# Will this change to a Trainium2 kernel pass its check?

The kernel runs 3 model parts in a row (switch, bloom560, glmedge) on the 8 cores of one Trainium2 chip. It is written with Tile and Bass and kept as a source tree under src/, which a build step joins into one file. The check builds it, runs it in the instruction-level simulator with the race detector on, and compares the outputs with a reference. The source before the change passes.

## The change

~~~diff
--- a/src/common/linear.py
+++ b/src/common/linear.py
@@ -17,11 +17,11 @@
         product(ps, part)
         each(ps, part)
         at += width
-def spread(env, out, row, engines):
+def spread(env, out, row, engines, bank="low"):
     width = row.shape[-1] // len(engines)
     for n, on in enumerate(engines):
         part = slice(n * width, (n + 1) * width)
-        ps = env.ps("low", [P, width], F32)
+        ps = env.ps(bank, [P, width], F32)
         accumulate(env, ps[:], [(env.consts.ones[0:1, :], row[:, part])])
         evacuate(env, out[:, part], ps[:], on)
 def evacuate(env, out, in_, on, scale=None, bias=None):
--- a/src/schedule.py
+++ b/src/schedule.py
@@ -44,14 +44,14 @@
     sw_inputs.load_tokens(env, t)
     sw_inputs.load_weights(env, t, "qk")
     sw_inputs.load_gates(env, t)
-    sent = sw_qkv.norm(env, t, lambda: sw_qkv.gained_weights(env, t, "q", env.nc.vector))
+    sent = sw_qkv.norm(env, t)
     sw_inputs.load_tables(env, t, sent, lambda: sw_inputs.load_weights(env, t, "v", sent))
-    sw_qkv.gained_weights(env, t, "k", env.nc.vector)
+    sw_qkv.gained_weights(env, t, "qk", env.nc.vector)
     busiest = sw_route.Busiest(env, t)
     busiest.masks()
+    sw_inputs.load_own(env, t, sw_qkv.first_half(env, t))
     t["gm"] = env.sb("sw_gm")
-    spread(env, t["gm"], t["gm_row"], ("act", "act"))
-    sw_inputs.load_own(env, t, sw_qkv.first_half(env, t))
+    spread(env, t["gm"], t["gm_row"], ("act", "act"), "mid")
     late = env.vec.load(LATE, "v_late_rows")
     env.w.open("start")
     env.consts.rest()
--- a/src/switch/qkv.py
+++ b/src/switch/qkv.py
@@ -4,7 +4,7 @@
 from src.common.norms import inverse_root, sum_squares
 from src.common.transpose import transpose_blocks
 from src.switch.config import D, EPS, KD
-def norm(env, t, beside):
+def norm(env, t):
     nc, scales, scaled, flipped = env.nc, {}, {}, {}
     def squares(g):
         ss = scales[g] = env.sb("sw_ss")
@@ -29,13 +29,11 @@
     copy(0), copy(1)
     inverse_root(env, scales[1][:], scales[1][:], 1.0 / D, EPS)
     keep_warm(env, 2, "half")
-    beside()
     scale(2), scale(3)
     flip(2), flip(3)
     copy(2)
     last = copy(3)
     t["swap"].run(*(t["swap"].to_peer(tile(i), tile(i), t["ht"][i // 2][:, :, :, :]) for i in range(4)))
-    keep_warm(env, 6, "half")
     return last
 def gained_weights(env, t, names, on):
     ga = bcast(t["g_a"][:], 64)
~~~

## Review

Starting from the diff alone: the hunk in src/schedule.py moves the spread of gm_row after first_half, changes its bank, and alters the gained_weights call. What does the surrounding order in src/schedule.py look like, before and after these lines?

~~~text
$ cat -n src/schedule.py | sed -n '1,80p'
1	from src.bloom import attend as bl_attend
2	from src.bloom import inputs as bl_inputs
3	from src.bloom import mlp as bl_mlp
4	from src.bloom import norm as bl_norm
5	from src.bloom import output as bl_output
6	from src.bloom import project as bl_project
7	from src.bloom import qkv as bl_qkv
8	from src.bloom.plan import BL_SLOTS
9	from src.common.env import Env
10	from src.common.linear import keep_warm, spread
11	from src.common.plan import COMMON_SLOTS, attention_slots
12	from src.common.vectors import LATE
13	from src.glm import down as gl_down
14	from src.glm import hidden as gl_hidden
15	from src.glm import inputs as gl_inputs
16	from src.glm import output as gl_output
17	from src.glm import prep as gl_prep
18	from src.glm.plan import GL_SLOTS
19	from src.switch import attend as sw_attend
20	from src.switch import combine as sw_combine
21	from src.switch import inputs as sw_inputs
22	from src.switch import project as sw_project
23	from src.switch import qkv as sw_qkv
24	from src.switch import route as sw_route
25	from src.switch.config import BIAS_A, BIAS_B
26	from src.switch.plan import SW_SLOTS
27	ORDER = ["sw.norm", "sw.qkv", "sw.attn", "sw.proj", "sw.combine", "bl.norm", "bl.qkv", "bl.attn", "bl.proj", "bl.hot",
28	         "bl.cold", "gl.hidden", "gl.down", "bl.last", "gl.out"]
29	def run(tc, ins, outs):
30	    slots = COMMON_SLOTS + SW_SLOTS + BL_SLOTS + GL_SLOTS + attention_slots("sw") + attention_slots("bl")
31	    env = Env(tc, ins, outs, slots, ORDER, sw_inputs.SW_LOADS + bl_inputs.BL_LOADS + gl_inputs.GL_LOADS)
32	    with tc.manual_schedule():
33	        switch(env)
34	        bloom(env)
35	        glm(env)
36	    env.close()
37	def switch(env):
38	    t, b = env.t, env.b
39	    env.enter("sw.norm")
40	    env.find_core()
41	    sw_inputs.load_gain(env, t)
42	    sw_attend.open_swap(env, t)
43	    env.consts.first()
44	    sw_inputs.load_tokens(env, t)
45	    sw_inputs.load_weights(env, t, "qk")
46	    sw_inputs.load_gates(env, t)
47	    sent = sw_qkv.norm(env, t, lambda: sw_qkv.gained_weights(env, t, "q", env.nc.vector))
48	    sw_inputs.load_tables(env, t, sent, lambda: sw_inputs.load_weights(env, t, "v", sent))
49	    sw_qkv.gained_weights(env, t, "k", env.nc.vector)
50	    busiest = sw_route.Busiest(env, t)
51	    busiest.masks()
52	    t["gm"] = env.sb("sw_gm")
53	    spread(env, t["gm"], t["gm_row"], ("act", "act"))
54	    sw_inputs.load_own(env, t, sw_qkv.first_half(env, t))
55	    late = env.vec.load(LATE, "v_late_rows")
56	    env.w.open("start")
57	    env.consts.rest()
58	    sw_attend.prepare(env, t)
59	    sw_qkv.gained_weights(env, t, "v", env.nc.gpsimd)
60	    sw_inputs.spread_table(env.nc.gpsimd, t["bias_b"], BIAS_B)
61	    env.consts.places()
62	    bl_inputs.clear_folded(env, b)
63	    bl_inputs.load_norm(env, b)
64	    env.enter("sw.qkv")
65	    q, q_b, q_a = sw_qkv.second_half(env, t, lambda: sw_inputs.spread_table(env.nc.vector, t["bias_a"], BIAS_A))
66	    bl_inputs.load_slope(env, b)
67	    env.w.small_loads()
68	    env.consts.orders()
69	    sw_inputs.share_wo(env, t)
70	    env.enter("sw.attn")
71	    t["v"] = env.sb("sw_v")
72	    v = sw_qkv.values(env, t)
73	    sw_attend.attend(env, t, [lambda: (q(), v[0]()), lambda: (q_b(), v[1]()), lambda: (q_a(), v[2]())], busiest.by_core)
74	    sw_attend.swap(env, t)
75	    env.enter("sw.proj")
76	    sw_inputs.share_b(env, t)
77	    keep_warm(env, 2, "low")
78	    busiest.packed()
79	    keep_warm(env, 2, "half")
80	    busiest.rounds()
~~~

src/schedule.py lines 47 to 54 show that the q gains move from inside norm to after load_tables and that the gm spread moves behind first_half. From the diff's src/switch/qkv.py hunks: what do norm, gained_weights, first_half and second_half allocate, and on which banks?

~~~text
$ cat -n src/switch/qkv.py | sed -n '1,80p'
1	import concourse.bass as bass
2	from src.common.kinds import ALU, F32, P, bcast
3	from src.common.linear import accumulate, evacuate, keep_warm
4	from src.common.norms import inverse_root, sum_squares
5	from src.common.transpose import transpose_blocks
6	from src.switch.config import D, EPS, KD
7	def norm(env, t, beside):
8	    nc, scales, scaled, flipped = env.nc, {}, {}, {}
9	    def squares(g):
10	        ss = scales[g] = env.sb("sw_ss")
11	        for i in (0, 1):
12	            sum_squares(env, ss[:, i:i + 1], t["x"][2 * g + i][:], env.sb("sw_sq")[:], on="act" if i else "dve")
13	    def scale(i):
14	        xs = scaled[i] = env.sb("sw_xs")
15	        nc.vector.tensor_scalar(out=xs[:], in0=t["x"][i][:], scalar1=scales[i // 2][:, i % 2:i % 2 + 1], scalar2=None, op0=ALU.mult)
16	    def flip(i):
17	        flipped[i] = transpose_blocks(env, "low" if i % 2 else "mid", scaled.pop(i), KD, step=KD)
18	    def copy(i):
19	        tiles = t["ht"][i // 2][:].rearrange("p (a two) k t -> p a two (k t)", two=2)
20	        return nc.vector.tensor_copy(out=tiles[:, i % 2, bass.ds(env.half, 1), :], in_=flipped.pop(i)[:].rearrange("p k t -> p (k t)").unsqueeze(1))
21	    def tile(i):
22	        return lambda rank: t["ht"][i // 2][:, i % 2 * 2 + rank % 2, :, :].rearrange("p k t -> p (k t)")
23	    keep_warm(env, 7, "half")
24	    squares(0)
25	    inverse_root(env, scales[0][:], scales[0][:], 1.0 / D, EPS)
26	    scale(0), scale(1)
27	    flip(0), flip(1)
28	    squares(1)
29	    copy(0), copy(1)
30	    inverse_root(env, scales[1][:], scales[1][:], 1.0 / D, EPS)
31	    keep_warm(env, 2, "half")
32	    beside()
33	    scale(2), scale(3)
34	    flip(2), flip(3)
35	    copy(2)
36	    last = copy(3)
37	    t["swap"].run(*(t["swap"].to_peer(tile(i), tile(i), t["ht"][i // 2][:, :, :, :]) for i in range(4)))
38	    keep_warm(env, 6, "half")
39	    return last
40	def gained_weights(env, t, names, on):
41	    ga = bcast(t["g_a"][:], 64)
42	    for name in names:
43	        raw = t["raw_" + name]
44	        w = t["w" + name] = env.sb("sw_w" + name)
45	        on.tensor_tensor(out=w[:, :, 0:64], in0=raw[:, :, bass.ds(env.half * 64, 64)], in1=ga, op=ALU.mult)
46	        on.tensor_tensor(out=w[:, :, 64:128], in0=raw[:, :, 128:192], in1=ga, op=ALU.mult)
47	def backwards(ap):
48	    return ap.rearrange("p (n t) -> p n t", t=P)[:, :, ::-1]
49	def product(env, t, name, n, bank):
50	    return accumulate(env, bank.rearrange("p (i t) -> p i t", i=4), (
51	        (t["w" + name][:, k, :], t["ht"][n][:, :, k, :]) for k in range(KD)))[0]
52	def first_half(env, t):
53	    t["q_ps"], t["k_ps"] = env.ps("lows", [P, 1024], F32), [env.ps("half", [P, 512], F32) for _ in range(2)]
54	    first = product(env, t, "q", 0, t["q_ps"][:, 0:512])
55	    product(env, t, "k", 0, t["k_ps"][0][:])
56	    return first
57	def second_half(env, t, beside):
58	    t["k"] = [env.sb(f"sw_k{n}") for n in range(2)]
59	    tiles = t["q_ps"][:].rearrange("p (n t) -> p n t", t=P)
60	    def copy_q(n, on):
61	        evacuate(env, backwards(t["q"][n][0:64, :]), tiles[0:64, n * 4:n * 4 + 4], on, scale=0.125)
62	    def copy_b():
63	        evacuate(env, backwards(t["qb"][64:128, :]), tiles[64:128, bass.ds(env.half * 4, 4), :], "dve", scale=0.125)
64	    copy_q(0, "dve")
65	    beside()
66	    evacuate(env, t["k"][0][:], t["k_ps"][0][:], "act")
67	    product(env, t, "k", 1, t["k_ps"][1][:])
68	    evacuate(env, t["k"][1][:], t["k_ps"][1][:], "act")
69	    return lambda: product(env, t, "q", 1, t["q_ps"][:, 512:1024]), copy_b, lambda: copy_q(1, "act")
70	def values(env, t):
71	    banks = {}
72	    def products(*tiles):
73	        for j in tiles:
74	            if j % 4 == 0:
75	                banks[j // 4] = env.ps("mid", [P, 4, P], F32)
76	            accumulate(env, banks[j // 4][:, j % 4, :], ((t["ht"][j // 4][:, j % 4, k, :], t["wv"][:, k, :]) for k in range(KD)))
77	    def copy(n):
78	        evacuate(env, t["v"][:, 4 * n:4 * n + 4, :], banks[n][:], "act")
79	    return [lambda: products(0, 1), lambda: (products(2, 3), copy(0)), lambda: (products(4, 5, 6, 7), copy(1))]
~~~

src/switch/qkv.py lines 10 to 56: norm takes sw_ss, sw_sq, sw_xs, flips on low and mid; first_half holds lows and two half tiles. Open hazards: moved sw_wq memory, mid reuse by gm, DMA waits on sent, load_own order. From schedule.py lines 48 and 54: what do load_tables and load_own in src/switch/inputs.py do with sent and the first product?

~~~text
$ cat -n src/switch/inputs.py | sed -n '1,80p'
1	from src.common.kinds import P, rows
2	from src.common.order import PLACES, after
3	from src.common.stream import Load, matrix
4	from src.switch.config import BIAS_A, BIAS_B, D, EXPERTS, ROW, TILES
5	SW_LOADS = [
6	    Load("sw_gate", "start", matrix("switch_w_gate", 0)),
7	    Load("sw_up", "start", matrix("switch_w_up", 0)),
8	    Load("sw_down", "start", matrix("switch_w_down", 0), (0, 4)),
9	    Load("sw_down", "sw.proj", matrix("switch_w_down", 0), (4, 8)),
10	    Load("sw_down", "experts", matrix("switch_w_down", 0), (8, 12)),
11	]
12	def load_gain(env, t):
13	    t["g_a"] = env.sb("sw_ga")
14	    with env.nc.allow_non_contiguous_dma("a gain, six numbers a partition"):
15	        env.nc.scalar.dma_start(out=t["g_a"][:], in_=env.ins["switch_g_a"][:].rearrange("(p k) -> p k", p=P))
16	def load_tokens(env, t):
17	    t["x"] = [env.sb("sw_x") for _ in range(TILES // 2)]
18	    for i, x in enumerate(t["x"]):
19	        env.nc.sync.dma_start(out=x[:], in_=rows(env.ins["switch_x"], env.half * (P * D) + 2 * i * P * D, [[D, P], [1, D]]))
20	def load_weights(env, t, names, behind=None):
21	    for name in names:
22	        raw = t["raw_" + name] = env.sb("sw_raw_w")
23	        env.w.group([raw], [(raw[:], env.ins["switch_w_" + name][:, :].rearrange("(p k) c -> p k c", p=P))], behind)
24	def load_tables(env, t, behind, between):
25	    t["bias_a"], t["bias_b"] = env.sb("sw_bias_a"), env.sb("sw_bias_b")
26	    bias = env.ins["switch_pos_bias"]
27	    for table, at, width in ((t["bias_a"], env.half * ROW, BIAS_A), (t["bias_b"], 2 * ROW + 512 - env.half * 512, BIAS_B)):
28	        load = env.nc.sync.dma_start(out=table[0:64, :], in_=rows(bias, at, [[1, 64], [1, width + 64]]))
29	        after(env, load, behind)
30	        if table is t["bias_a"]:
31	            between()
32	def spread_table(on, table, width):
33	    on.tensor_copy(out=table[64:P, 0:width], in_=table[0:64, 64:64 + width])
34	def load_own(env, t, behind):
35	    ins, t["own"] = env.ins, env.sb("sw_own")
36	    head, pair, w_o, mine = 64 * D, 3 * 64 * D, ins["switch_w_o"], t["wo"][0]
37	    env.w.group([mine], [dma for i in range(2) for dma in (
38	        (mine[:, 1, i, :], rows(w_o, env.half * (2 * pair) + i * pair + head, [[D, P], [1, D]])),
39	        (mine[0:64, 0, i, :], rows(w_o, env.half * (2 * pair) + i * pair, [[D, 64], [1, D]])))], behind)
40	    env.w.group([t["own"]], own_rows(env, "switch_x", D, t["own"]))
41	def own_rows(env, name, width, tile):
42	    return [(tile[part, :], rows(env.ins[name], env.pid * (P * width) + parity * width, [[2 * width, P // 2], [1, width]]))
43	            for parity, part in PLACES]
44	def load_gates(env, t):
45	    t["gates"], t["gown"], t["gm_row"] = (env.sb("sw_" + n) for n in ("gates", "gown", "gm_row"))
46	    env.w.group([t["gates"], t["gown"], t["gm_row"]], [
47	        (t["gates"][:], env.ins["switch_gates"][:, :].rearrange("(p n) e -> p n e", p=P)),
48	        *own_rows(env, "switch_gates", EXPERTS, t["gown"]), (t["gm_row"][:], rows(env.ins["switch_g_m"], 0, [[D, 1], [1, D]]))])
49	def share_wo(env, t):
50	    mine, theirs = t["wo"]
51	    t["swap"].run(*(t["swap"].to_peer(*(wo[parts, h, :, :].rearrange("p i d -> p (i d)") for wo in (theirs, mine)))
52	                    for h, parts in ((1, slice(0, P)), (0, slice(0, 64)))))
53	def share_b(env, t):
54	    for wo in t["wo"]:
55	        env.nc.scalar.copy(out=wo[64:P, 0, :, :], in_=wo[64:P, 1, :, :])
~~~

Also from the diff: the slots behind the names in src/switch/qkv.py lines 10 to 54 and schedule.py line 52 decide the memory hazard. Where are sw_gm, sw_wq, sw_wk, sw_xs, sw_sq, sw_ss and the banks low, lows, mid and half declared or used?

~~~text
$ grep -rnE '"(sw_gm|sw_wq|sw_wk|sw_w|sw_xs|sw_sq|sw_ss|lows|low|mid|half|sw_raw[a-z_]*)"' src
src/bloom/norm.py:33:    flipped = [turn_blocks(env, bank, xh[:, k:NEW], KQ // 2, KQ, env.consts.natural) for bank, k in (("mid", 0), ("low", KQ // 2))]
src/bloom/norm.py:44:    flipped = [transpose_blocks(env, bank, xh[:, half * 512:(half + 1) * 512], KD // 2) for half, bank in ((0, "mid"), (1, "low"))]
src/bloom/inputs.py:41:    ps = env.ps("low", [P, 4], F32)
src/bloom/mlp.py:17:    bank = env.ps("low" if b["turn"] % 2 else "mid", [P, out.shape[1], HALF], F32)
src/bloom/project.py:13:    b["proj_ps"] = [env.ps(bank, [P, part.stop - part.start], F32) for bank, part in zip(("mid", "low", "mid"), PIECES)]
src/bloom/attend.py:37:    steps = [Step([unit(i, 0), unit(i, 1)], flip(i), made[group_of(i)], bank="wide" if i in ORDER[6:] else "low") for i in ORDER]
src/bloom/qkv.py:25:        self.ps = {(name, n): env.ps(bank, [P, 512], F32)[:] for n in range(2) for name, bank in (("q", "low"), ("k", "half"))}
src/bloom/qkv.py:26:        self.vs = [env.ps("mid", [P, 4, P], F32) for _ in range(2)]
src/switch/experts.py:9:RING = ["mid", "low", "mid", "low"]
src/switch/experts.py:125:    banks = [env.ps(bank, [P, HALF_D], F32) for bank in ("mid", "low")]
src/switch/inputs.py:22:        raw = t["raw_" + name] = env.sb("sw_raw_w")
src/switch/route.py:19:        nc, t, ps = self.nc, self.t, self.env.ps("mid", [P, 2, EXPERTS], F32)
src/switch/route.py:27:        nc, t, ps = self.nc, self.t, self.env.ps("mid", [P, EXPERTS], F32)
src/switch/route.py:33:        nc, t, row = self.nc, self.t, self.env.ps("mid", [P, P], F32)
src/switch/route.py:53:    turned = env.ps("low", [P, P], BF16)
src/switch/route.py:65:    flipped = env.ps("low", [P, STACK, P], BF16)
src/switch/route.py:75:    nc, had, ps = env.nc, env.sb("sw_had"), env.ps("low", [P, EXPERTS], F32)
src/switch/project.py:7:    t["proj_ps"] = [env.ps(bank, [P, THIRD], F32) for bank in ("mid", "low", "mid")]
src/switch/project.py:37:    t["x2_parts"] = [env.sb(f"sw_x2_{n}") for n in ("high", "low")]
src/switch/plan.py:5:    Slot("sw_sq", (D,), "sw.norm", "sw.norm", bufs=2),
src/switch/plan.py:6:    Slot("sw_ss", (2,), "sw.norm", "sw.norm", "f32", bufs=2),
src/switch/plan.py:7:    Slot("sw_xs", (D,), "sw.norm", "sw.norm", bufs=4),
src/switch/plan.py:9:    Slot("sw_raw_w", (KD, 192), "sw.norm", "sw.attn", bufs=3),
src/switch/plan.py:11:    Slot("sw_wq", (KD, 128), "sw.norm", "sw.attn"),
src/switch/plan.py:12:    Slot("sw_wk", (KD, 128), "sw.norm", "sw.qkv"),
src/switch/plan.py:24:    Slot("sw_gm", (D,), "sw.norm", "sw.proj"),
src/switch/plan.py:31:    *(Slot(f"sw_x2_{n}", (D,), "sw.proj", "sw.combine") for n in ("high", "low")),
src/switch/attend.py:41:    steps = [Step([unit(head, i)], flip(head, i), groups[(i >= 4) + (i == 7)], "AB"[head], "wide" if i == 7 else "low")
src/switch/combine.py:12:        banks = [env.ps("low" if n == 1 and j else "half", [P, THIRD], F32)[:] for j in range(STACK)]
src/switch/combine.py:32:                pick(env, t, t["out"], part, [env.ps(bank, [P, THIRD], F32)[:] for bank in ("mid", "low")])
src/switch/qkv.py:10:        ss = scales[g] = env.sb("sw_ss")
src/switch/qkv.py:12:            sum_squares(env, ss[:, i:i + 1], t["x"][2 * g + i][:], env.sb("sw_sq")[:], on="act" if i else "dve")
src/switch/qkv.py:14:        xs = scaled[i] = env.sb("sw_xs")
src/switch/qkv.py:17:        flipped[i] = transpose_blocks(env, "low" if i % 2 else "mid", scaled.pop(i), KD, step=KD)
src/switch/qkv.py:23:    keep_warm(env, 7, "half")
src/switch/qkv.py:31:    keep_warm(env, 2, "half")
src/switch/qkv.py:38:    keep_warm(env, 6, "half")
src/switch/qkv.py:44:        w = t["w" + name] = env.sb("sw_w" + name)
src/switch/qkv.py:53:    t["q_ps"], t["k_ps"] = env.ps("lows", [P, 1024], F32), [env.ps("half", [P, 512], F32) for _ in range(2)]
src/switch/qkv.py:75:                banks[j // 4] = env.ps("mid", [P, 4, P], F32)
(56 lines in all)
~~~

The slots sw_sq, sw_ss and sw_xs end in sw.norm (src/switch/plan.py lines 5 to 7), sw_wq, sw_wk and sw_gm begin there; load_own orders its wo group behind the first product. From env.sb and env.ps in the diff: where are these defined, and where are the bank tags lows and low set up?

~~~text
$ grep -rnE 'def (sb|ps|enter|load|group|after|keep_warm)|lows|low\b|\bmid\b|\bhalf=|wide|Arena|arena' src/common
src/common/arena.py:7:BANKS = {"wide": (0, 2, 2), "half": (2, 1, 2), "mid": (4, 1, 2), "low": (6, 1, 2), "lows": (6, 2, 1)}
src/common/arena.py:38:class Arena:
src/common/arena.py:43:        self.pool = env.stack.enter_context(env.tc.tile_pool(name="arena", bufs=1))
src/common/arena.py:46:    def enter(self, stage):
src/common/arena.py:49:    def sbuf(self, name):
src/common/arena.py:58:    def psum(self, name, shape, dtype):
src/common/stream.py:25:    def group(self, tiles, dmas, behind=None, queue="sync"):
src/common/order.py:7:def after(env, late, early, sync=True, why="order by hand"):
src/common/plan.py:1:from src.common.arena import Slot
src/common/vectors.py:11:    def load(self, batch, rows_slot):
src/common/vectors.py:20:        ps = env.ps("low", [P, P], BF16)
src/common/env.py:3:from src.common.arena import Arena
src/common/env.py:11:        self.arena = Arena(self, slots, order)
src/common/env.py:20:    def enter(self, stage):
src/common/env.py:21:        self.arena.enter(stage)
src/common/env.py:37:    def sb(self, name):
src/common/env.py:38:        return self.arena.sbuf(name)
src/common/env.py:39:    def ps(self, name, shape, dtype):
src/common/env.py:40:        return self.arena.psum(name, shape, dtype)
src/common/linear.py:7:def keep_warm(env, turns, bank="mid"):
src/common/linear.py:16:        ps = env.ps("low" if n % 2 else "mid", [P, width], F32)
src/common/linear.py:24:        ps = env.ps("low", [P, width], F32)
src/common/attention.py:16:    def __init__(self, parts: dict, bank="low"):
src/common/attention.py:19:    def __init__(self, units, flip: Callable, group: Group, part="", bank="low"):
src/common/attention.py:27:    def sb(self, name):
src/common/attention.py:33:        ps = self.s_ps[i] = self.env.ps("wide", [P, 1024], F32)
src/common/attention.py:57:                ps = self.env.ps("mid", [P, 8, P], BF16)
~~~

src/common/arena.py line 7 gives low banks 6 and 7 singly, lows both of them, mid banks 4 and 5, half banks 2 and 3. How do sbuf and psum in this file assign addresses?

~~~text
$ cat -n src/common/arena.py | sed -n '1,80p'
1	from dataclasses import dataclass
2	from math import prod
3	from concourse import mybir
4	from src.common.kinds import BF16, F32, P
5	SBUF_BYTES = 212_863 // 32 * 32
6	SIZE = {"bf16": 2, "f32": 4, "i32": 4}
7	BANKS = {"wide": (0, 2, 2), "half": (2, 1, 2), "mid": (4, 1, 2), "low": (6, 1, 2), "lows": (6, 2, 1)}
8	BANK_BYTES = 2048
9	@dataclass
10	class Slot:
11	    name: str
12	    shape: tuple
13	    first: str
14	    last: str
15	    dtype: str = "bf16"
16	    bufs: int = 1
17	    parts: int = P
18	    @property
19	    def bytes(self):
20	        return -(-prod(self.shape) * SIZE[self.dtype] // 32) * 32
21	def place(slots, order):
22	    at = {stage: i for i, stage in enumerate(order)}
23	    spans = {s.name: (at[s.first], at[s.last]) for s in slots}
24	    assert len(spans) == len(slots), "two slots have one name"
25	    placed, offsets = [], {}
26	    for s in sorted(slots, key=lambda s: (spans[s.name][0] - spans[s.name][1], -s.bytes * s.bufs)):
27	        a, b = spans[s.name]
28	        taken = sorted((o, o + n) for o, n, c, d in placed if c <= b and a <= d)
29	        off = 0
30	        for lo, hi in taken:
31	            if off + s.bytes * s.bufs <= lo:
32	                break
33	            off = max(off, hi)
34	        assert off + s.bytes * s.bufs <= SBUF_BYTES, f"{s.name}: {off} + {s.bytes * s.bufs} bytes do not fit"
35	        placed.append((off, s.bytes * s.bufs, a, b))
36	        offsets[s.name] = off
37	    return offsets
38	class Arena:
39	    def __init__(self, env, slots, order):
40	        self.slots = {s.name: s for s in slots}
41	        self.offsets = place(slots, order)
42	        self.types = {"bf16": BF16, "f32": F32, "i32": mybir.dt.int32}
43	        self.pool = env.stack.enter_context(env.tc.tile_pool(name="arena", bufs=1))
44	        self.banks = env.stack.enter_context(env.tc.psum_pool(name="banks", bufs=1))
45	        self.order, self.now, self.count = list(order), 0, 0
46	    def enter(self, stage):
47	        self.now += 1
48	        assert self.order[self.now - 1] == stage, f"stage {stage} is out of order"
49	    def sbuf(self, name):
50	        s = self.slots[name]
51	        now = self.order[self.now - 1]
52	        live = self.order[self.order.index(s.first):self.order.index(s.last) + 1]
53	        assert now in live, f"{name} lives in {live}, not in {now}"
54	        self.count += 1
55	        return self.pool.tile(
56	            [s.parts, *s.shape], self.types[s.dtype], name=f"{name}_{self.count}", tag=name, bufs=s.bufs,
57	            offset=self.offsets[name])
58	    def psum(self, name, shape, dtype):
59	        first, banks, bufs = BANKS[name]
60	        self.count += 1
61	        assert prod(shape[1:]) * (4 if dtype == F32 else 2) <= banks * BANK_BYTES
62	        return self.banks.tile(
63	            shape, dtype, name=f"{name}_{self.count}", tag=name, bufs=bufs, offset=first * BANK_BYTES,
64	            padded_shape=[P, banks * BANK_BYTES // (4 if dtype == F32 else 2)] if len(shape) == 2 else None)
~~~

From the diff's src/common/linear.py hunk: on which engine does spread with act evacuate, what does accumulate return, and what does the removed keep_warm of six turns allocate?

~~~text
$ cat -n src/common/linear.py | sed -n '1,60p'
1	from src.common.kinds import ACT, ALU, F32, P
2	def accumulate(env, out, pairs, start=True, stop=True):
3	    pairs = list(pairs)
4	    mms = [env.nc.tensor.matmul(out, lhsT=lhsT, rhs=rhs, start=start and i == 0, stop=stop and i == len(pairs) - 1)
5	           for i, (lhsT, rhs) in enumerate(pairs)]
6	    return mms[0], mms[-1]
7	def keep_warm(env, turns, bank="mid"):
8	    ps = env.ps(bank, [P, 512], F32)
9	    for _ in range(turns):
10	        last = env.nc.tensor.matmul(ps[:], lhsT=env.consts.ident[:], rhs=env.consts.warm[:], start=True, stop=True)
11	    return last
12	def pieces(env, widths, product, each):
13	    at = 0
14	    for n, width in enumerate(widths):
15	        part = slice(at, at + width)
16	        ps = env.ps("low" if n % 2 else "mid", [P, width], F32)
17	        product(ps, part)
18	        each(ps, part)
19	        at += width
20	def spread(env, out, row, engines):
21	    width = row.shape[-1] // len(engines)
22	    for n, on in enumerate(engines):
23	        part = slice(n * width, (n + 1) * width)
24	        ps = env.ps("low", [P, width], F32)
25	        accumulate(env, ps[:], [(env.consts.ones[0:1, :], row[:, part])])
26	        evacuate(env, out[:, part], ps[:], on)
27	def evacuate(env, out, in_, on, scale=None, bias=None):
28	    nc = env.nc
29	    if on == "act":
30	        if scale is None and bias is None:
31	            return nc.scalar.copy(out=out, in_=in_)
32	        if bias is None:
33	            return nc.scalar.mul(out=out, in_=in_, mul=scale)
34	        return nc.scalar.activation(out=out, in_=in_, func=ACT.Identity, bias=bias, scale=1.0 if scale is None else scale)
35	    if scale is None and bias is None:
36	        return nc.vector.tensor_copy(out=out, in_=in_)
37	    if bias is None:
38	        return nc.vector.tensor_scalar(out=out, in0=in_, scalar1=scale, scalar2=None, op0=ALU.mult)
39	    if scale is None:
40	        return nc.vector.tensor_scalar(out=out, in0=in_, scalar1=bias, scalar2=None, op0=ALU.add)
41	    return nc.vector.tensor_scalar(out=out, in0=in_, scalar1=scale, scalar2=bias, op0=ALU.mult, op1=ALU.add)
~~~

From sw_wq and sw_raw_w printed by the grep: how do the lifetimes and the number of buffers in src/switch/plan.py stand for raw_v, which load_weights requests as a third sw_raw_w, and for all sw.norm tiles?

~~~text
$ cat -n src/switch/plan.py | sed -n '1,40p'
1	from src.common.arena import Slot
2	from src.switch.config import BIAS_A, BIAS_B, D, EXPERTS, F, KD, KF, SPARE, STACK
3	SW_SLOTS = [
4	    Slot("sw_x", (D,), "sw.norm", "sw.norm", bufs=4),
5	    Slot("sw_sq", (D,), "sw.norm", "sw.norm", bufs=2),
6	    Slot("sw_ss", (2,), "sw.norm", "sw.norm", "f32", bufs=2),
7	    Slot("sw_xs", (D,), "sw.norm", "sw.norm", bufs=4),
8	    *(Slot(f"sw_ht{n}", (4, KD, 128), "sw.norm", "sw.attn") for n in range(2)),
9	    Slot("sw_raw_w", (KD, 192), "sw.norm", "sw.attn", bufs=3),
10	    Slot("sw_ga", (KD,), "sw.norm", "sw.qkv"),
11	    Slot("sw_wq", (KD, 128), "sw.norm", "sw.attn"),
12	    Slot("sw_wk", (KD, 128), "sw.norm", "sw.qkv"),
13	    Slot("sw_wv", (KD, 128), "sw.norm", "sw.attn"),
14	    Slot("sw_bias_a", (BIAS_A + 64,), "sw.norm", "sw.attn"),
15	    Slot("sw_bias_b", (BIAS_B + 64,), "sw.norm", "sw.attn"),
16	    *(Slot(f"sw_q{n}", (512,), "sw.norm", "sw.attn") for n in range(2)),
17	    Slot("sw_qb", (512,), "sw.norm", "sw.attn"),
18	    *(Slot(f"sw_k{n}", (512,), "sw.qkv", "sw.attn") for n in range(2)),
19	    Slot("sw_v", (8, 128), "sw.attn", "sw.attn"),
20	    Slot("sw_mix_t", (8, 128), "sw.norm", "sw.proj"),
21	    Slot("sw_mix_in", (8, 128), "sw.norm", "sw.proj"),
22	    *(Slot(f"sw_wo{who}", (2, 2, D), "sw.norm", "sw.proj") for who in range(2)),
23	    Slot("sw_own", (D,), "sw.norm", "sw.proj"),
24	    Slot("sw_gm", (D,), "sw.norm", "sw.proj"),
25	    Slot("sw_gm_row", (D,), "sw.norm", "sw.proj", parts=1),
26	    Slot("sw_x2", (D,), "sw.proj", "sw.combine", "f32"),
27	    Slot("sw_sq2", (D // 2,), "sw.proj", "sw.proj", bufs=2),
28	    Slot("sw_sums", (2,), "sw.proj", "sw.proj", "f32"),
29	    Slot("sw_ss2", (1,), "sw.proj", "sw.combine", "f32"),
30	    Slot("sw_h2", (D,), "sw.proj", "sw.combine"),
31	    *(Slot(f"sw_x2_{n}", (D,), "sw.proj", "sw.combine") for n in ("high", "low")),
32	    Slot("sw_gates", (8, EXPERTS), "sw.norm", "sw.combine"),
33	    Slot("sw_gown", (EXPERTS,), "sw.norm", "sw.combine"),
34	    Slot("sw_each", (EXPERTS,), "sw.norm", "sw.combine"),
35	    Slot("sw_by_core", (16,), "sw.norm", "sw.combine"),
36	    Slot("sw_mask", (8, EXPERTS), "sw.norm", "sw.combine"),
37	    Slot("sw_mown", (EXPERTS,), "sw.norm", "sw.combine"),
38	    Slot("sw_most", (2,), "sw.norm", "sw.combine", "f32"),
39	    Slot("sw_rounds", (1,), "sw.norm", "sw.combine", "i32"),
40	    Slot("sw_pos", (EXPERTS,), "sw.norm", "sw.combine", "f32"),
~~~

mid spans banks 4 and 5, so gm no longer shares banks 6 and 7 with lows. The q gains formerly stood on DVE ahead of copy(3), the instruction sent, so raw_q had landed before bias and raw_v loads began; that guard is gone. How does group in src/common/stream.py count its DMAs?

~~~text
$ cat -n src/common/stream.py | sed -n '1,80p'
1	from dataclasses import dataclass
2	from typing import Callable
3	from src.common.kinds import P
4	from src.common.order import after
5	RING = 4
6	LONGEST = 2048
7	@dataclass
8	class Load:
9	    slot: str
10	    window: str
11	    source: Callable
12	    part: tuple = (0, None)
13	    base: int = 0
14	def matrix(name, tile=None):
15	    def source(env):
16	        w = env.ins[name]
17	        w = w[:, :] if tile is None else w[tile, :, :]
18	        return w.rearrange("(k p) c -> p k c", p=P)
19	    return source
20	class Stream:
21	    def __init__(self, env, loads):
22	        self.env, self.loads, self.tiles, self.turn = env, loads, {}, 0
23	        self.sems = [env.tc.alloc_semaphore(f"stream{i}") for i in range(RING)]
24	        self.small = []
25	    def group(self, tiles, dmas, behind=None, queue="sync"):
26	        sem = self.sems[self.turn % RING]
27	        self.turn += 1
28	        with self.env.tc.tile_critical(name="loads", done={(sem, 16 * len(dmas)): tiles}) as section:
29	            for dst, src in dmas:
30	                getattr(self.env.nc, queue).dma_start(out=dst, in_=src).then_inc(sem, 16)
31	        if behind is not None:
32	            after(self.env, section, behind)
33	    def later(self, tile, dmas):
34	        self.small.append((tile, dmas))
35	    def small_loads(self):
36	        dmas, sem = [dma for _, dmas in self.small for dma in dmas], self.env.tc.alloc_semaphore("small")
37	        with self.env.tc.tile_critical(name="small", done={(sem, 16 * len(dmas)): [tile for tile, _ in self.small]}):
38	            for dst, src in dmas:
39	                self.env.nc.gpsimd.dma_start(out=dst, in_=src).then_inc(sem, 16)
40	    def open(self, window, behind=None):
41	        for load in self.loads:
42	            if load.window == window:
43	                self.group([self.tile(load.slot)], self.dmas(load), behind)
44	    def tile(self, slot):
45	        if slot not in self.tiles:
46	            self.tiles[slot] = self.env.sb(slot)
47	        return self.tiles[slot]
48	    def dmas(self, load):
49	        src, dst, (first, last) = load.source(self.env), self.tile(load.slot), load.part
50	        width = src.shape[2] // -(-src.shape[2] // LONGEST)
51	        cols = [slice(at, at + width) for at in range(0, src.shape[2], width)]
52	        return [(dst[:, k - load.base, part], src[:, k, part]) for k in range(first, last or src.shape[1]) for part in cols]
53	    def __getitem__(self, slot):
54	        return self.tiles[slot]
~~~

From the grep, mid is used in src/switch/route.py lines 19, 27 and 33, and schedule.py line 51 calls masks just before the gm spread. Which mid tiles stay live across the moved gm spread, and which engine reads them?

~~~text
$ cat -n src/switch/route.py | sed -n '1,60p'
1	from src.common.kinds import ALU, AX, BF16, F32, P, bcast
2	from src.switch.config import EXPERTS, SLOTS, SPARE, STACK
3	import concourse.bass as bass
4	FAR = 4096.0
5	DEEP = SLOTS // STACK
6	class Busiest:
7	    def __init__(self, env, t):
8	        self.env, self.nc, self.t = env, env.nc, t
9	        for n in ("mask", "each", "most", "by_core", "rounds", "mown", "pos", "over", "upto", "place"):
10	            t[n] = env.sb("sw_" + n)
11	    def masks(self):
12	        nc, t = self.nc, self.t
13	        nc.vector.tensor_scalar(out=t["mask"][:], in0=t["gates"][:], scalar1=0.0, scalar2=None, op0=ALU.not_equal)
14	        with nc.allow_low_precision("counts up to 8"):
15	            nc.vector.reduce_sum(out=t["each"][:], in_=t["mask"][:].rearrange("p n e -> p e n"), axis=AX.X)
16	        nc.vector.tensor_scalar(out=t["mown"][:], in0=t["gown"][:], scalar1=0.0, scalar2=None, op0=ALU.not_equal)
17	        nc.vector.tensor_scalar(out=t["pos"][:], in0=t["mown"][:], scalar1=-FAR, scalar2=FAR, op0=ALU.mult, op1=ALU.add)
18	    def by_core(self):
19	        nc, t, ps = self.nc, self.t, self.env.ps("mid", [P, 2, EXPERTS], F32)
20	        nc.tensor.matmul(ps[:, 0, :], lhsT=self.env.consts.block[:], rhs=t["each"][:], start=True, stop=True)
21	        nc.tensor.matmul(ps[:, 1, :], lhsT=self.env.consts.before[:], rhs=t["mown"][:], start=True, stop=True)
22	        nc.vector.tensor_scalar(out=t["over"][:], in0=ps[:, 0, :], scalar1=-float(DEEP), scalar2=0.0, op0=ALU.add, op1=ALU.max)
23	        nc.vector.tensor_scalar(out=t["over"][:], in0=t["over"][:], scalar1=float(DEEP), scalar2=None, op0=ALU.min)
24	        nc.vector.reduce_max(out=t["most"][:, 0:1], in_=ps[:, 0, :], axis=AX.X)
25	        nc.vector.tensor_tensor(out=t["pos"][:], in0=t["pos"][:], in1=ps[:, 1, :], op=ALU.add)
26	    def packed(self):
27	        nc, t, ps = self.nc, self.t, self.env.ps("mid", [P, EXPERTS], F32)
28	        nc.tensor.matmul(ps[:], lhsT=self.env.consts.earlier[:], rhs=t["over"][:], start=True, stop=True)
29	        nc.vector.tensor_tensor(out=t["upto"][:], in0=ps[:], in1=t["over"][:], op=ALU.add)
30	        nc.vector.reduce_max(out=t["most"][:, 1:2], in_=t["upto"][:], axis=AX.X)
31	        nc.vector.tensor_tensor(out=t["by_core"][:, 0:1], in0=t["most"][:, 0:1], in1=t["most"][:, 1:2], op=ALU.max)
32	    def rounds(self):
33	        nc, t, row = self.nc, self.t, self.env.ps("mid", [P, P], F32)
34	        nc.tensor.matmul(row[0:1, :], lhsT=t["by_core"][:, 0:1], rhs=self.env.consts.ident[:], start=True, stop=True)
35	        nc.vector.reduce_max(out=t["most"][0:1, 1:2], in_=row[0:1, :], axis=AX.X)
36	        nc.vector.tensor_copy(out=t["rounds"][0:1, :], in_=t["most"][0:1, 1:2])
37	def load_most(env, t):
38	    t["most_here"] = env.nc.values_load(t["rounds"][0:1, 0:1], min_val=0, max_val=P)
39	def packers(env, t):
40	    nc, place, e = env.nc, t["place"], bass.ds(env.pid, 1)
41	    for n in ("pack", "unpack", "gone"):
42	        t[n] = env.sb("sw_" + n)
43	    raw, slot = env.sb("sw_slot_raw"), env.sb("sw_slot")
44	    nc.vector.tensor_scalar(out=raw[:], in0=env.consts.place[:], scalar1=DEEP - 1, scalar2=None, op0=ALU.bitwise_and)
45	    nc.vector.tensor_copy(out=slot[:], in_=raw[:])
46	    nc.vector.tensor_tensor(out=t["gone"][:], in0=t["over"][:, e], in1=slot[:], op=ALU.is_le)
47	    nc.vector.tensor_tensor(out=place[:], in0=t["upto"][:, e], in1=t["over"][:, e], op=ALU.subtract)
48	    nc.vector.tensor_tensor(out=place[:], in0=place[:], in1=slot[:], op=ALU.add)
49	    nc.vector.scalar_tensor_tensor(out=place[:], in0=t["gone"][:], scalar=FAR, in1=place[:], op0=ALU.mult, op1=ALU.add)
50	    count = env.consts.count[:, 0:SPARE].unsqueeze(1).broadcast_to([P, P // SPARE, SPARE])
51	    nc.vector.tensor_scalar(out=t["pack"][:].rearrange("p (g c) -> p g c", c=SPARE), in0=count, scalar1=place[:], scalar2=None,
52	                            op0=ALU.is_equal)
53	    turned = env.ps("low", [P, P], BF16)
54	    nc.tensor.transpose(turned[:], t["pack"][:], env.consts.ident[:])
55	    nc.scalar.copy(out=t["unpack"][:], in_=turned[:])
56	def pickers(env, t):
57	    nc = env.nc
58	    pick, gpick = (t[n][:].rearrange("p j (e c) -> p e j c", e=EXPERTS) for n in ("pick", "gpick"))
59	    shape = [P, EXPERTS, STACK, DEEP]
60	    count = env.consts.count[:, 0:SLOTS].rearrange("p (j c) -> p j c", j=STACK).unsqueeze(1).broadcast_to(shape)
~~~

From src/switch/qkv.py line 37 the swap to the peer writes ht, and the gm evacuation on act now stands behind products that read ht. Where are open_swap, to_peer, run and the semaphores of the swap defined?

~~~text
$ grep -rnE 'def (run|to_peer|open_swap|swap|prepare|after|transpose_blocks)|class .*Swap|semaphore|wait_ge|then_inc|tile_critical|remote|broadcast_dma' src
src/bloom/mlp.py:43:def swap(b, odd, part):
src/bloom/attend.py:8:def open_swap(env, t, b):
src/bloom/attend.py:43:def swap(env, b):
src/switch/attend.py:6:def open_swap(env, t):
src/switch/attend.py:9:def prepare(env, t):
src/switch/attend.py:50:def swap(env, t):
src/schedule.py:29:def run(tc, ins, outs):
src/common/transpose.py:2:def transpose_blocks(env, bank, x, n, step=1):
src/common/pipe.py:14:        instruction.then_inc(self.sem(on), 1)
src/common/pipe.py:23:                self.engine(on).wait_ge(self.sem(mark[0]), mark[1])
src/common/pipe.py:33:        with self.env.tc.tile_critical(name=self.name, done=done):
src/common/stream.py:23:        self.sems = [env.tc.alloc_semaphore(f"stream{i}") for i in range(RING)]
src/common/stream.py:28:        with self.env.tc.tile_critical(name="loads", done={(sem, 16 * len(dmas)): tiles}) as section:
src/common/stream.py:30:                getattr(self.env.nc, queue).dma_start(out=dst, in_=src).then_inc(sem, 16)
src/common/stream.py:36:        dmas, sem = [dma for _, dmas in self.small for dma in dmas], self.env.tc.alloc_semaphore("small")
src/common/stream.py:37:        with self.env.tc.tile_critical(name="small", done={(sem, 16 * len(dmas)): [tile for tile, _ in self.small]}):
src/common/stream.py:39:                self.env.nc.gpsimd.dma_start(out=dst, in_=src).then_inc(sem, 16)
src/common/order.py:7:def after(env, late, early, sync=True, why="order by hand"):
src/common/env.py:24:            self.pipe_sems[key] = self.tc.alloc_semaphore("_".join(str(x) for x in key))
src/common/attention.py:105:    def run(self, extra, turns, tail):
src/common/exchange.py:17:        assert len(taken) == count, "open the link with more semaphores"
src/common/exchange.py:21:        count = self.cc.remote_dma_broadcast_einops(dst, src, remote_sem=sem, local_sem=self.own, **{kind: pattern})
src/common/exchange.py:23:            self.sent = [n + self.env.nc.gpsimd.remote_dma_broadcast_local_sem_inc for n in self.sent]
src/common/exchange.py:25:    def run(self, *steps):
src/common/exchange.py:33:        self.cc.remote_dma(dst, src, remote_sem=sem, pid=core.pnc, routing_id=core.rid, dma_engine_mask=mask,
src/common/exchange.py:36:    def to_peer(self, dst, src, whole=None):
src/common/exchange.py:54:                self.cc.remote_dma_fused(fan_out(arm, sem, dst[first:first + rows], src), local_sem=self.own)
~~~

Route.py lines 11 to 17 use no PSUM. Stream.py lines 5 and 26 to 32 reuse four semaphores: gates and gm_row count on stream2, as does the start window's first load; the gm wait formerly stood on PE before first. Own follows raw_k on stream1. What do the docs say on reusing a tile_critical done semaphore and DMA completion order?

~~~text
$ grep -rnE 'done=|done semaphore|reus.*(semaphore|sem\b)|semaphore.*(reus|again|earlier|previous|race)|race detector|same queue|FIFO|complete.*(in order|out of order)' docs
(library or docs, not printed)
~~~

The docs lines did not show how a done semaphore may be reused, so that question stays open. The bank and memory questions are settled as far as the printed lines go. Does the check on the changed kernel accept the reuse of stream1 and stream2 and the new order?

## Verdict

1. The change moves the q gains from inside norm to just before the k gains, moves the gm spread behind first_half, puts it on mid and drops a six-turn warm-up.
2. Banks: arena.py line 7 gives low and lows banks 6 and 7. The old spread used low before qkv.py line 53 took lows. It now uses mid, banks 4 and 5, apart from lows and half. The earlier mid tenants in norm are flips 0 and 2, read by copy on DVE. masks (route.py lines 13-17) takes no PSUM.
3. Memory: plan.py lines 9-12 and 24-25 keep raw weights, wq, wk, gm and gm_row live past sw.norm; three raw buffers hold q, k and v. Each gain precedes its product in program order.
4. Blocking: copy(3) no longer waits for raw_q. The first product needs ht and wq, neither of which needs gm, so no cycle was seen. The engine of the swap was not read.
5. Weightiest risk: stream.py line 5 has four semaphores. gates and gm_row use stream2, reused by the start window; the gm wait on PE no longer precedes first, behind which load_own stands. The old code already reused stream1 (raw_k, then own) without a printed wait between. Tile likely orders reuse of a done semaphore, but no line read proves it. This hazard remains open and is weighed as unlikely to fire.

Forecast: passes.

## The check

~~~text
tile_stack_switch_bloom560_glmedge.py: 43 modules, 2037 lines
Relative error of output 0 in the simulator: 4.018e-03
Relative error of output 1 in the simulator: 6.735e-03
Relative error of output 2 in the simulator: 7.660e-03
1 passed
~~~

## What the pass rests on

The changed kernel passed with relative errors 4.018e-03, 6.735e-03 and 7.660e-03; that does not show why. The bank choice for gm looks decisive, yet src/common/vectors.py line 20 also takes low and schedule.py line 55 calls vec.load after lows is held. Does load itself take that low tile, or a later step?

~~~text
$ cat -n src/common/vectors.py | sed -n '1,35p'
1	from src.common.kinds import BF16, P
2	LATE = [
3	    ("bloom560_g_m", 8), ("bloom560_b_m", 8), ("bloom560_b_q", 1),
4	    ("bloom560_b_k", 1), ("bloom560_b_v", 1), ("bloom560_b_up", 8), ("glmedge_g_m", 16),
5	]
6	def count(batch):
7	    return sum(k for _, k in batch)
8	class Vectors:
9	    def __init__(self, env):
10	        self.env, self.at = env, {}
11	    def load(self, batch, rows_slot):
12	        tile, row, dmas = self.env.sb(rows_slot), 0, []
13	        for name, k in batch:
14	            dmas.append((tile[row:row + k, :], self.env.ins[name][:].rearrange("(k p) -> k p", p=P)))
15	            row += k
16	        self.env.w.later(tile, dmas)
17	        return tile
18	    def turn(self, batch, tile, cols_slot):
19	        env, n = self.env, count(batch)
20	        ps = env.ps("low", [P, P], BF16)
21	        env.nc.tensor.transpose(ps[:, 0:n], tile[0:n, :], env.consts.ident[0:n, 0:n])
22	        cols = self.late = env.sb(cols_slot)
23	        env.nc.vector.tensor_copy(out=cols[:], in_=ps[:, 0:n])
24	        row = 0
25	        for name, k in batch:
26	            self.at[name] = cols[:, row:row + k]
27	            row += k
28	    def __getitem__(self, name):
29	        return self.at[name]
~~~

From arena.py lines 7 and 62 to 64, low and lows are tags with given offsets that overlap. What do lib/concourse/tile.py and its neighbours say on a tile whose offset overlaps a live tile of another tag: does it wait for a release?

~~~text
$ grep -rnE 'overlap.*(tile|slot|tag|offset)|(tile|slot|tag|offset).*overlap|waiting for tile slot' lib/concourse
(library or docs, not printed)
~~~

src/common/vectors.py lines 11 to 17 show that load takes no PSUM; turn takes low at line 20. The grep in lib/concourse did not show how an overlap of pinned tags is ordered. Does returning the moved gm spread to low, with lows held on banks 6 and 7, block the build?

The bank argument keeps the moved gm spread off banks 6 and 7. At that point first_half has taken lows there, and the last product into it and copy_q(1) come only in sw.attn. On low, the gm matmul would have to wait for q_ps to be released while standing on PE ahead of the second q product, which comes before that release. The wait would be circular, so Tile's scheduler should report a deadlock at the build over a tile slot.

~~~diff
--- a/src/schedule.py
+++ b/src/schedule.py
@@ -51,7 +51,7 @@
     busiest.masks()
     sw_inputs.load_own(env, t, sw_qkv.first_half(env, t))
     t["gm"] = env.sb("sw_gm")
-    spread(env, t["gm"], t["gm_row"], ("act", "act"), "mid")
+    spread(env, t["gm"], t["gm_row"], ("act", "act"))
     late = env.vec.load(LATE, "v_late_rows")
     env.w.open("start")
     env.consts.rest()
~~~

The build should stop with a deadlock from Tile's scheduler: the low tile of the gm spread would wait for the release of the lows tile held by first_half, and the simulator should never run.

~~~text
tile_stack_switch_bloom560_glmedge.py: 43 modules, 2037 lines
E   concourse.bass_interp.DeadlockException: Deadlock detected!
E   Tile low_57_801 (needed by I-802, InstMatmult from src/common/linear.py:4) is waiting for a slot of tag 'low' of pool 'banks' (bufs=2); live tiles on the bytes of that tag's free slots: lows_52_772.
E   If tiles on the same bytes must be live at the same time, give one of them other bytes, for example with offset= or a larger ring window.
Core 0 deadlocked waiting for tile slot low_57_801 (space=PSUM, bytes=262144, tag=Some("low_banks_98")) in I-802
(cores stuck: [0]; every core's waits and its program are in check.log)
1 failed
~~~

## Why

In src/schedule.py the changed kernel spreads gm after first_half, which has taken the lows tile q_ps on banks 6 and 7 (src/common/arena.py line 7); its second q product is issued only in sw.attn, behind the gm matmuls. The argument "mid" puts gm's PSUM tiles on banks 4 and 5. With it taken away, Tile's scheduler stopped the build: low_57_801, needed by a matmul from src/common/linear.py line 4, waited for a slot while lows_52_772 was live on its bytes. The runs do not isolate the moved q gains, the dropped warm-up or the reuse of stream semaphores. In these runs, spreading gm on low passed before lows was taken, spreading it on mid passed afterwards, and spreading it on low afterwards deadlocked at the build.

Read before the verdict: src/schedule.py:1-80, src/switch/qkv.py:1-80, src/switch/inputs.py:1-80, src/common/arena.py:1-80, src/common/linear.py:1-60, src/switch/plan.py:1-40, src/common/stream.py:1-80, src/switch/route.py:1-60.
